# Will this change to a Trainium2 kernel pass its check?

The kernel runs 3 model parts in a row (opt350, modernb, gemma1b) on the 8 cores of one Trainium2 chip. It is written with Tile and Bass and kept as a source tree under src/, which a build step joins into one file. The check builds it, runs it in the instruction-level simulator with the race detector on, and compares the outputs with a reference. The source before the change passes.

## The change

~~~diff
--- a/src/common/arena.py
+++ b/src/common/arena.py
@@ -10,8 +10,8 @@
     "mid": (BASE + 40 * K, 16 * K),
     "eastmid": (BASE + 10 * K, 46 * K),
     "up": (BASE + 56 * K, 32 * K),
-    "down": (BASE + 88 * K, 33536),
-    "west": (BASE + 88 * K + 33536, 83 * K - 33536),
+    "down": (BASE + 88 * K, 27 * K),
+    "west": (BASE + 115 * K, 56 * K),
     "act": (BASE + 171 * K, 36 * K),
 }
 class Arena:
--- a/src/gemma1b/layer.py
+++ b/src/gemma1b/layer.py
@@ -15,7 +15,6 @@
 Gelu = mybir.ActivationFunctionType.Gelu_apprx_tanh
 def begin(cx, g):
     plan.load_gain(cx, g)
-    cx.pool.tick(cx.pool.eng.memset(g.pad, 0.0))
     g.shared = shares(cx, g)
 def keys(cx, g, s, after):
     g.staged[s] = cx.stream.load(*plan.cache(cx, "k", s, g.kst[s][:]), after=after)
@@ -30,6 +29,7 @@
     modernb_plan.load(cx, m, 3, [sent])
     values(cx, g, 1, [t.wo_free])
     g.w.update(cx.stream.run(plan.projections(cx, g, ("wv",)), after=[t.up_free], who=ZERO))
+    plan.mlp_load(cx, g, "wgate", [t.down_free], OTHERS, 0, WITH_MODERNB)
 def clear(cx, g, t):
     cache.clear_values(cx, g, [t.wo_free])
 def attention_weights(cx, g, m, t, sent):
@@ -37,9 +37,13 @@
     g.w.update(cx.stream.run(plan.projections(cx, g, ("wk", "wq")), after=[t.down_free], who=ZERO))
     values(cx, g, 0, g.keys_turned)
     g.w["wo"] = cx.stream.load(*plan.rows(cx, "w_o", g.wo[:]), after=[m.kv_used])
+    plan.mlp_load(cx, g, "wgate", [], OTHERS, WITH_MODERNB)
+WITH_MODERNB = 2
+AHEAD = 5
 def mlp_weights(cx, g, m):
-    for name, after in (("wgate", m.up_free), ("wup", m.up_free), ("wdown", m.picked)):
-        plan.mlp_load(cx, g, name, [after], OTHERS)
+    for who in (ZERO, OTHERS):
+        plan.mlp_load(cx, g, "wup", [m.up_free], who)
+    plan.mlp_load(cx, g, "wdown", [m.picked], OTHERS, 0, AHEAD)
 def small(cx, g):
     cache.clear_new(cx, g)
     g.weighted = factor_weights(cx, g)
@@ -48,7 +52,7 @@
     with section(cx, "gemma1b_tokens"):
         projected = project_tokens(cx, g, g.w, m.y1T, [m.picked])
         marks = heads(cx, g, m.y1T, projected)
-        for name in ("wgate", "wup", "wdown"):
+        for name in ("wgate", "wdown"):
             plan.mlp_load(cx, g, name, [marks[0]], ZERO)
 def attention(cx, g):
     with section(cx, "gemma1b_attention"):
@@ -63,7 +67,7 @@
         shifted = att.peak(cx, g, duo, full)
         mix = att.weigh(cx, g, r, duo, shifted, [value, *g.values])
         load_table(cx, Gelu)
-        project(cx, g, g.w, [mix])
+        plan.mlp_load(cx, g, "wdown", [project(cx, g, g.w, [mix])], OTHERS, AHEAD, 8)
         choose(cx, g)
         warm(cx, 12, cx.ring.peek(cx.pe))
 def feed(cx, g):
--- a/src/gemma1b/plan.py
+++ b/src/gemma1b/plan.py
@@ -10,9 +10,8 @@
     t.kT = m.place("g_kT", "east", 0, [128, OWN, 2, BLK, 128])
     t.kst = [m.place(f"g_kst{s}", "eastmid", 17408 + 8704 * s, [128, BLK, E]) for s in range(OWN)]
     t.v = m.place("g_v", "eastmid", 26112, [128, OWN, BLK + 1, E])
-    mlp = lambda lo: cx.down[:, lo:lo + KT * HID].rearrange("p (j c) -> p j c", j=KT)
-    t.wgate, t.wup = mlp(0), mlp(KT * HID)
-    t.pad = cx.down[:, 13824:2 * KT * HID]
+    mlp = lambda tile: tile[:, 0:KT * HID].rearrange("p (j c) -> p j c", j=KT)
+    t.wgate, t.wup = mlp(cx.up), mlp(cx.down)
     t.wdown = cx.low[0:HALF, 0:8 * D].rearrange("p (a n) -> p a n", a=8)
     view = lambda lo, n: cx.up[:, lo:lo + KT * n].rearrange("p (j c) -> p j c", j=KT)
     t.wk, t.wv, t.wq = view(0, E), view(KT * E, E), view(2 * KT * E, 1024)
@@ -98,18 +97,17 @@
         src = cx.ins["gemma1b_g_m2"][q * OUT4:(q + 1) * OUT4].unsqueeze(0).to_broadcast([32, OUT4])
         cx.sp.eng.dma_start(out=t.gain4[32 * q:32 * q + 32, :], in_=src).then_inc(cx.gain_sem, 16)
     t.gain_in = (cx.gain_sem, 64)
-def mlp_load(cx, t, name, after, who):
+def mlp_load(cx, t, name, after, who, lo=0, hi=9):
     tile, src = getattr(t, name), cx.ins[f"gemma1b_w_{name[1:]}"]
     first, n = (FF - ZERO_HID, ZERO_HID) if who == ZERO else ((cx.sp.pid + 6) % 7 * HID, HID)
     if name != "wdown":
-        w = src[:, bass.ds(first, n)].rearrange("(a p) n -> p a n", p=128)
-        parts = [(tile[:, :, 0:n], w)]
+        parts = [(tile[:, lo:hi, 0:n], src[:, bass.ds(first, n)].rearrange("(a p) n -> p a n", p=128)[:, lo:hi, :])]
     else:
         full = n // HALF
-        parts = [(tile[:, 0:full, :], src[bass.ds(first, full * HALF), :].rearrange("(a p) n -> p a n", p=HALF))]
-        if n % HALF:
-            rest = src[first + full * HALF:first + n, :].unsqueeze(1)
-            parts.append((tile[0:n % HALF, full:full + 1, :], rest))
+        w = src[bass.ds(first, full * HALF), :].rearrange("(a p) n -> p a n", p=HALF)
+        parts = [(tile[:, lo:min(hi, full), :], w[:, lo:min(hi, full), :])]
+        if n % HALF and hi > full:
+            parts.append((tile[0:n % HALF, full:full + 1, :], src[first + full * HALF:first + n, :].unsqueeze(1)))
     for dst, w in parts:
         t.w[name] = t.w.get(name, []) + cx.stream.load(dst, w, after, who)
 
--- a/src/modernb/plan.py
+++ b/src/modernb/plan.py
@@ -8,7 +8,7 @@
     t.wv = m.place("m_wv", "west", 9216, [128, KT, D])
     t.wq = m.place("m_wq", "west", 18432, [128, KT, D])
     view = lambda tile, lo, tiles, n: tile[:, lo:lo + tiles * n].rearrange("p (j c) -> p j c", j=tiles)
-    cx.down = m.place("down", "down", 0, [128, 16704])
+    cx.down = m.place("down", "down", 0, [128, 2 * KT * FF])
     cx.low = m.place("low", "west", 27648, [128, (KT + HT) * D])
     t.wo, t.wdown = view(cx.low, 0, KT, D), view(cx.low, KT * D, HT, D)
     t.wgate, t.wup = view(cx.down, 0, KT, FF), view(cx.down, KT * FF, KT, FF)
--- a/src/opt350/layer.py
+++ b/src/opt350/layer.py
@@ -51,7 +51,7 @@
     with section(cx, "opt350_up_own", cx.sp, by_lanes=[t.hidT]):
         cx.pe.see(*t.x1)
         t.hid_own = hidden_own(cx, t, t.w)
-        loads(t.hid_own[-1])
+        loads(t.hid_own[3])
 def peers(cx, t, idle):
     with section(cx, "opt350_peers", by_lanes=[t.hidT]):
         idle()
--- a/src/opt350/project.py
+++ b/src/opt350/project.py
@@ -17,7 +17,8 @@
     for n in (0, 1):
         cut = slice(n * 512, (n + 1) * 512)
         last = pe.eng.matmul(acc[0:OWN, cut], lhsT=cx.ident[0:OWN, 0:OWN], rhs=t.xown[:, cut], start=False, stop=False)
-    return pe.tick(last)
+        mark = mark if n else pe.tick(last)
+    return mark
 def out_projection(cx, t, w, acc):
     pe = cx.pe
     pe.see(w["wo"])
~~~

## Review

The change moves arena sections, weight tiles and load waits. In what order does the gemma1b layer load its weights, and which marks guard each load before the change?

~~~text
$ cat -n src/gemma1b/layer.py | sed -n '1,77p'
1	from concourse import mybir
2	from src.common.section import section
3	from src.common.ahead import load_table, warm
4	from src.common.stream import OTHERS, ZERO
5	from src.gemma1b import attention as att
6	from src.gemma1b import cache, plan
7	from src.gemma1b.finish import finish, residual
8	from src.gemma1b.heads import heads, new_value
9	from src.gemma1b.heads import project as project_tokens
10	from src.gemma1b.heads import weights as factor_weights
11	from src.gemma1b.mlp import choose, down, hidden, shares
12	from src.gemma1b.project import project
13	from src.modernb import plan as modernb_plan
14	Exp = mybir.ActivationFunctionType.Exp
15	Gelu = mybir.ActivationFunctionType.Gelu_apprx_tanh
16	def begin(cx, g):
17	    plan.load_gain(cx, g)
18	    cx.pool.tick(cx.pool.eng.memset(g.pad, 0.0))
19	    g.shared = shares(cx, g)
20	def keys(cx, g, s, after):
21	    g.staged[s] = cx.stream.load(*plan.cache(cx, "k", s, g.kst[s][:]), after=after)
22	def values(cx, g, s, after=()):
23	    g.values += cx.stream.load(*plan.cache(cx, "v", s, g.v[:, s, 0:17, :]), after=after)
24	def turn_waiting(cx, g):
25	    cache.turn_keys(cx, g, cx.dve)
26	def turn_norming(cx, g):
27	    for _ in range(4):
28	        cache.turn_keys(cx, g, cx.act, cx.act)
29	def key_weights(cx, g, m, t, sent):
30	    modernb_plan.load(cx, m, 3, [sent])
31	    values(cx, g, 1, [t.wo_free])
32	    g.w.update(cx.stream.run(plan.projections(cx, g, ("wv",)), after=[t.up_free], who=ZERO))
33	def clear(cx, g, t):
34	    cache.clear_values(cx, g, [t.wo_free])
35	def attention_weights(cx, g, m, t, sent):
36	    modernb_plan.load(cx, m, 4, [sent])
37	    g.w.update(cx.stream.run(plan.projections(cx, g, ("wk", "wq")), after=[t.down_free], who=ZERO))
38	    values(cx, g, 0, g.keys_turned)
39	    g.w["wo"] = cx.stream.load(*plan.rows(cx, "w_o", g.wo[:]), after=[m.kv_used])
40	def mlp_weights(cx, g, m):
41	    for name, after in (("wgate", m.up_free), ("wup", m.up_free), ("wdown", m.picked)):
42	        plan.mlp_load(cx, g, name, [after], OTHERS)
43	def small(cx, g):
44	    cache.clear_new(cx, g)
45	    g.weighted = factor_weights(cx, g)
46	    cache.gains(cx, g)
47	def tokens(cx, g, m):
48	    with section(cx, "gemma1b_tokens"):
49	        projected = project_tokens(cx, g, g.w, m.y1T, [m.picked])
50	        marks = heads(cx, g, m.y1T, projected)
51	        for name in ("wgate", "wup", "wdown"):
52	            plan.mlp_load(cx, g, name, [marks[0]], ZERO)
53	def attention(cx, g):
54	    with section(cx, "gemma1b_attention"):
55	        load_table(cx, Exp)
56	        q = g.got[:, 0:16].rearrange("p (f h c) -> p f h c", f=2, h=4)
57	        k, v = (g.got[:, at:at + 4].rearrange("p (f c) -> p f c", f=2) for at in (16, 20))
58	        x = g.got[:, 24:36].rearrange("p (j c) -> p j c", j=6)
59	        cx.dve.tick(cx.dve.eng.tensor_copy(g.x[:, 0:6, :], x))
60	        cx.dve.tick(cx.dve.eng.tensor_copy(g.x[:, 6:9, :], x[:, 0:3, :]))
61	        r, duo, full = att.scores(cx, g, q, k, g.keys_turned)
62	        value = new_value(cx, g, v, [])
63	        shifted = att.peak(cx, g, duo, full)
64	        mix = att.weigh(cx, g, r, duo, shifted, [value, *g.values])
65	        load_table(cx, Gelu)
66	        project(cx, g, g.w, [mix])
67	        choose(cx, g)
68	        warm(cx, 12, cx.ring.peek(cx.pe))
69	def feed(cx, g):
70	    with section(cx, "gemma1b_mlp"):
71	        down(cx, g, g.w, [hidden(cx, g, g.w)])
72	        cx.sp.see(g.w["wdown"])
73	def last(cx, g):
74	    with section(cx, "gemma1b_residual"):
75	        rest = residual(cx, g)
76	    with section(cx, "gemma1b_finish"):
77	        finish(cx, g, rest)
~~~

The change moves wgate and wup in gemma1b/plan.py. Which offsets do the gemma1b tiles have in the sections?

~~~text
$ cat -n src/gemma1b/plan.py | sed -n '1,80p'
1	from types import SimpleNamespace
2	from concourse import bass
3	from src.common.arena import F32
4	from src.common.stream import ZERO
5	from src.gemma1b.config import BLK, D, E, FF, HALF, HID, HID4, KT, OUT4, OWN, TOK, ZERO_HID
6	SMALL = 4608
7	def place(cx):
8	    m = cx.mem
9	    t = SimpleNamespace(w={}, turned_keys=0, keys_turned=[], staged={}, values=[])
10	    t.kT = m.place("g_kT", "east", 0, [128, OWN, 2, BLK, 128])
11	    t.kst = [m.place(f"g_kst{s}", "eastmid", 17408 + 8704 * s, [128, BLK, E]) for s in range(OWN)]
12	    t.v = m.place("g_v", "eastmid", 26112, [128, OWN, BLK + 1, E])
13	    mlp = lambda lo: cx.down[:, lo:lo + KT * HID].rearrange("p (j c) -> p j c", j=KT)
14	    t.wgate, t.wup = mlp(0), mlp(KT * HID)
15	    t.pad = cx.down[:, 13824:2 * KT * HID]
16	    t.wdown = cx.low[0:HALF, 0:8 * D].rearrange("p (a n) -> p a n", a=8)
17	    view = lambda lo, n: cx.up[:, lo:lo + KT * n].rearrange("p (j c) -> p j c", j=KT)
18	    t.wk, t.wv, t.wq = view(0, E), view(KT * E, E), view(2 * KT * E, 1024)
19	    t.wo = m.place("g_wo", "west", 0, [128, 8, D])
20	    t.mine = m.place("g_mine", "west", 50688, [HALF, 2, 4, 32])
21	    t.some = m.place("g_some", "west", 51200, [128, 8], F32)
22	    t.other = m.place("g_other", "west", 51232, [128, 1], F32)
23	    t.gain4 = m.place("g_gain4", "const", 2432, [128, OUT4])
24	    at = SMALL
25	    def small(name, shape, dtype=F32):
26	        nonlocal at
27	        size = (4 if dtype is F32 else 2)
28	        for n in shape[1:]:
29	            size *= n
30	        out = m.place(f"g_{name}", "act", at, shape, dtype)
31	        at += -(-size // 32) * 32
32	        return out
33	    bf = cx.ones.dtype
34	    t.pack = small("pack", [128, 8, 36], bf)
35	    t.got = small("got", [128, 36], bf)
36	    t.xq = small("xq", [128, KT, TOK], bf)
37	    t.xsq = small("xsq", [128, KT, TOK])
38	    t.xsum = small("xsum", [128, TOK])
39	    t.xsum6 = small("xsum6", [128, 6, TOK])
40	    t.part6 = small("part6", [128, 6, TOK])
41	    t.parts6 = small("parts6", [96, 3])
42	    t.ms6 = small("ms6", [96, 1])
43	    t.rstd6 = small("rstd6", [96, 1])
44	    t.diag6 = small("diag6", [96, 96])
45	    t.sq6 = small("sq6", [128, 6, 2, TOK])
46	    t.gain = small("gain", [128, 4, KT])
47	    t.gqk = small("gqk", [128, 5, 2])
48	    t.tail = small("tail", [1, 128], bf)
49	    t.x = small("x", [128, KT, OWN])
50	    t.xg1 = small("xg1", [128, KT, OWN])
51	    t.sq = small("sq", [128, KT, OWN])
52	    t.part2 = small("part2", [128, OWN], bf)
53	    t.ms2 = small("ms2", [128, OWN])
54	    t.rstd2 = small("rstd2", [128, OWN])
55	    t.vraw = small("vraw", [128, 2, TOK])
56	    t.qk = small("qk", [128, 5, 2, TOK])
57	    t.turn = small("turn", [128, 5, 2, TOK])
58	    t.turned = small("turned", [128, 5, 2, TOK])
59	    t.peak = small("peak", [128, 8])
60	    t.top = small("top", [8, 1])
61	    t.tops = small("tops", [8, OWN, BLK + 1, 4])
62	    t.pT = small("pT", [128, OWN, BLK + 1, 4], bf)
63	    t.sums = small("sums", [128, 8])
64	    t.rsum = small("rsum", [128, 8])
65	    t.mixT = small("mixT", [128, 8, OWN], bf)
66	    t.y = small("y", [128, KT, OWN])
67	    t.x2 = small("x2", [128, KT, OWN])
68	    t.x2all = small("x2all", [128, 8, KT, OWN])
69	    t.sq2 = small("sq2", [128, 8, KT, OWN])
70	    t.xg = small("xg", [128, KT, 32], bf)
71	    t.part4 = small("part4", [128, 32])
72	    t.high = small("high", [128, KT, 32], bf)
73	    t.low = small("low", [128, KT, 32], bf)
74	    t.ms4 = small("ms4", [128, 1])
75	    t.rstd4 = small("rstd4", [128, 1])
76	    t.sumsq = small("sumsq", [128, 1])
77	    t.gelu = small("gelu", [128, HID4], bf)
78	    t.hid = small("hid", [128, HID4], bf)
79	    t.hidT = small("hidT", [HALF, 2, 128], bf)
80	    t.part_out = small("part_out", [128, OUT4], bf)
~~~

The layer imports OTHERS and ZERO from common/stream.py. How does the stream queue a load, wait for its after marks and count semaphores?

~~~text
$ cat -n src/common/stream.py | sed -n '1,50p'
1	RING = 16
2	FULL = (7 << 18, 1 << 18)
3	START = (6 << 18, 1 << 19)
4	RUN = 8192
5	ZERO, OTHERS = ("zero",), ("others",)
6	ALL = ZERO + OTHERS
7	def cuts(n, parts):
8	    at = [n * i // parts for i in range(parts + 1)]
9	    return list(zip(at, at[1:]))
10	class Stream:
11	    def __init__(self, tc, lane):
12	        self.lane = lane
13	        self.ring = [tc.alloc_semaphore(f"stream{i}") for i in range(RING)]
14	        self.used = [()] * RING
15	        self.count = 0
16	        self.flying = []
17	        self.limit, self.size = START
18	    def load(self, dst, src, after=(), who=ALL):
19	        self.lane.see(*after)
20	        if dst.shape[0] > 16 and dst.shape[0] % 16:
21	            even = dst.shape[0] - dst.shape[0] % 16
22	            return [mark for cut in (slice(0, even), slice(even, dst.shape[0])) for mark in self.load(dst[cut], src[cut], (), who)]
23	        if len(dst.shape) == 2:
24	            return [self.piece(dst, src, 2 * dst.shape[0] * dst.shape[1], who)]
25	        rows, tiles, width = dst.shape
26	        marks = []
27	        for left, right in cuts(width, -(-2 * width // RUN)):
28	            size = 2 * rows * tiles * (right - left)
29	            for lo, hi in cuts(tiles, min(-(-size // self.size), tiles)):
30	                piece = (dst[:, lo:hi, left:right], src[:, lo:hi, left:right])
31	                marks.append(self.piece(*piece, size * (hi - lo) // tiles, who))
32	        return marks
33	    def piece(self, dst, src, size, who=ALL):
34	        turn, slot = divmod(self.count, RING)
35	        sem = self.ring[slot]
36	        self.lane.see(*self.used[slot])
37	        self.flying = [x for x in self.flying if x[0] not in self.used[slot]]
38	        while any(sum(n for _, n, cores in self.flying if core in cores) + size > self.limit for core in who):
39	            mark = next(mark for mark, _, cores in self.flying if set(cores) & set(who))
40	            self.lane.see(mark)
41	            self.flying = [x for x in self.flying if x[0] != mark]
42	        cond = None if who == ALL else self.lane.pid == 0 if who == ZERO else self.lane.pid != 0
43	        self.lane.eng.dma_start(out=dst, in_=src, cond=cond, max_dma_last_dim=RUN).then_inc(sem, 16)
44	        self.count += 1
45	        mark = (sem, 16 * (turn + 1))
46	        self.used[slot] = (mark,)
47	        self.flying.append((mark, size, who))
48	        return mark
49	    def run(self, loads, after=(), who=ALL):
50	        return {name: self.load(dst, src, after, who) for name, (dst, src) in loads.items()}
~~~

The change also resizes cx.down in modernb/plan.py. Which tiles lie in the down and west sections there?

~~~text
$ cat -n src/modernb/plan.py | sed -n '1,68p'
1	from types import SimpleNamespace
2	from src.common.arena import F32
3	from src.modernb.config import D, EDGE, FF, HALF, HT, KT, OWN, WIN
4	def place(cx):
5	    m = cx.mem
6	    t = SimpleNamespace(w={})
7	    t.wk = m.place("m_wk", "west", 0, [128, KT, D])
8	    t.wv = m.place("m_wv", "west", 9216, [128, KT, D])
9	    t.wq = m.place("m_wq", "west", 18432, [128, KT, D])
10	    view = lambda tile, lo, tiles, n: tile[:, lo:lo + tiles * n].rearrange("p (j c) -> p j c", j=tiles)
11	    cx.down = m.place("down", "down", 0, [128, 16704])
12	    cx.low = m.place("low", "west", 27648, [128, (KT + HT) * D])
13	    t.wo, t.wdown = view(cx.low, 0, KT, D), view(cx.low, KT * D, HT, D)
14	    t.wgate, t.wup = view(cx.down, 0, KT, FF), view(cx.down, KT * FF, KT, FF)
15	    t.mask = m.place("m_mask", "const", 7488, [128, WIN])
16	    t.maskT = m.place("m_maskT", "const", 7840, [HALF, 2, OWN])
17	    t.sel = m.place("m_sel", "const", 8032, [12, KT, HALF])
18	    t.cosT = m.place("m_cosT", "const", 9088, [128, OWN], F32)
19	    t.sinT = m.place("m_sinT", "const", 9280, [128, OWN], F32)
20	    t.rot = m.place("m_rot", "const", 9472, [128, 128])
21	    t.sign = m.place("m_sign", "const", 9728, [128, 1], F32)
22	    t.kv = [m.place(f"m_kv{i}", "act", 17408 + 1280 * i, [128, 2 * KT, (EDGE, OWN, OWN, EDGE)[i]]) for i in range(4)]
23	    t.first = m.place("m_first", "act", 15360, [128, 2 * KT, EDGE])
24	    t.last = m.place("m_last", "act", 15872, [128, 2 * KT, EDGE])
25	    t.h = m.place("m_h", "act", 0, [96, D])
26	    t.hT = m.place("m_hT", "act", 1536, [128, KT, OWN])
27	    t.kb = m.place("m_kb", "act", 2112, [128, KT, OWN])
28	    t.k1 = m.place("m_k1", "act", 2688, [128, KT, OWN], F32)
29	    t.k2 = m.place("m_k2", "act", 3840, [128, KT, OWN], F32)
30	    t.qb = m.place("m_qb", "act", 4992, [128, KT, OWN])
31	    t.q1 = m.place("m_q1", "act", 5568, [128, KT, OWN], F32)
32	    t.q2 = m.place("m_q2", "act", 6720, [128, KT, OWN], F32)
33	    t.mine = m.place("m_mine", "act", 7936, [128, 2 * KT, OWN])
34	    t.qT = m.place("m_qT", "act", 9088, [128, KT, OWN])
35	    t.win = m.place("m_win", "act", 9728, [128, 2 * KT, WIN])
36	    t.turns = m.place("m_turns", "act", 34880, [16, 2, 3, 128])
37	    t.turnrows = m.place("m_turnrows", "act", 36416, [16, 2, 96])
38	    t.v = m.place("m_v", "act", 31 * 1024, [HALF, 2, 12, 65])
39	    t.pT = m.place("m_pT", "act", 22528, [HALF, 12 * 96 + 64])
40	    t.mix = m.place("m_mix", "act", 24960, [128, KT, 64])
41	    t.mixT = m.place("m_mixT", "act", 25728, [128, KT, OWN])
42	    t.neg = m.place("m_neg", "act", 14080, [128, KT], F32)
43	    t.shift = m.place("m_shift", "act", 14112, [128, KT, 2])
44	    t.aug = m.place("m_aug", "act", 27712, [12, 2, KT, OWN])
45	    t.rsum = m.place("m_rsum", "act", 14080, [128, KT], F32)
46	    t.xT = m.place("m_xT", "act", 26752, [128, KT, OWN])
47	    t.c = m.place("m_c", "act", 25216, [128, KT, OWN], F32)
48	    t.cg = m.place("m_cg", "act", 3840, [128, KT, OWN], F32)
49	    t.vb = m.place("m_vb", "act", 2112, [128, KT, OWN])
50	    t.sqb = m.place("m_sqb", "act", 2688, [128, KT, OWN])
51	    t.ms = m.place("m_ms", "act", 27328, [OWN, 1], F32)
52	    t.rstd = m.place("m_rstd", "act", 27360, [OWN, 1], F32)
53	    t.diag = m.place("m_diag", "act", 27392, [OWN, OWN], F32)
54	    t.h2T = m.place("m_h2T", "act", 28576, [128, KT, OWN])
55	    t.gelu = m.place("m_gelu", "act", 27712, [128, HT, OWN])
56	    t.hidT = m.place("m_hidT", "act", 0, [128, HT, OWN])
57	    t.y1 = m.place("m_y1", "act", 1024, [OWN, D])
58	    t.y1T = m.place("m_y1T", "act", 2560, [128, KT, 16])
59	    t.yT = m.place("m_yT", "act", 29152, [128, KT, OWN])
60	    m.expose(*t.kv, t.first, t.last, t.mine, t.y1)
61	    return t
62	BATCHES = ((("wk", 0, 3),), (("wk", 3, 6), ("wv", 0, 6), ("wq", 0, 2)), (("wq", 2, 6), ("wgate", 0, 4)),
63	           (("wgate", 4, 6), ("wup", 0, 6)), (("wo", 0, 6), ("wdown", 0, 9),))
64	def load(cx, t, batch, after=()):
65	    for name, lo, hi in BATCHES[batch]:
66	        src = cx.ins[f"modernb_w_{name[1:]}"][:, :].rearrange("(j p) n -> p j n", p=128)
67	        t.w[name] = t.w.get(name, []) + cx.stream.load(getattr(t, name)[:, lo:hi, :], src[:, lo:hi, :], after)
68	        after = ()
~~~

plan.py places cx.down as [128, 16704] and cx.low at west 27648; in the stream, SP waits for the after marks, for the last mark of the ring slot and, at the byte limit, for flying transfers. Which values do KT, HID, ZERO_HID, HALF and FF of gemma1b have?

~~~text
$ cat -n src/gemma1b/config.py | sed -n '1,16p'
1	D, TOK, HEADS, E, PAST, FF = 1152, 16, 4, 256, 2176, 6912
2	CORES = 8
3	OWN = TOK // CORES
4	KT = D // 128
5	BLK = PAST // 128
6	HID = 928
7	ZERO_HID = FF - 7 * HID
8	HID4 = HID // 4
9	HALF = HID4 // 2
10	OUT4 = D // 4
11	EPS = 1e-6
12	SCALE = 0.0625
13	ALL = ("core_a", "core_b", "hbm")
14	SHARDS = {
15	    "gemma1b_k_past": (ALL, None, None, None), "gemma1b_v_past": (ALL, None, None, None),
16	}
~~~

The modernb views use FF, HT and KT of modernb/config.py. Which values give the size of the down tile 2 * KT * FF and of cx.low?

~~~text
$ cat -n src/modernb/config.py | sed -n '1,13p'
1	D, TOK, HEADS, E, FF = 768, 384, 12, 64, 1152
2	CORES = 8
3	OWN = TOK // CORES
4	KT = D // 128
5	HT = FF // 128
6	REACH = 64
7	EDGE = REACH - OWN
8	WIN = OWN + 2 * REACH
9	HALF = WIN // 2
10	EPS = 1e-5
11	SCALE = 0.125
12	ALL = ("core_a", "core_b", "hbm")
13	SHARDS = {"modernb_cos": (ALL, None), "modernb_sin": (ALL, None)}
~~~

The change resizes the down and west sections in the arena. How are sections, bounds and overlaps handled in common/arena.py?

~~~text
$ cat -n src/common/arena.py | sed -n '1,40p'
1	from concourse import mybir
2	BF = mybir.dt.bfloat16
3	F32 = mybir.dt.float32
4	SIZE = {BF: 2, F32: 4}
5	K = 1024
6	BASE = 16896
7	SPANS = {
8	    "const": (BASE, 10 * K),
9	    "east": (BASE + 10 * K, 30 * K),
10	    "mid": (BASE + 40 * K, 16 * K),
11	    "eastmid": (BASE + 10 * K, 46 * K),
12	    "up": (BASE + 56 * K, 32 * K),
13	    "down": (BASE + 88 * K, 33536),
14	    "west": (BASE + 88 * K + 33536, 83 * K - 33536),
15	    "act": (BASE + 171 * K, 36 * K),
16	}
17	class Arena:
18	    def __init__(self, nc):
19	        self.nc = nc
20	        self.placed, self.bytes, self.exposed = {}, {}, []
21	        self.duos = [nc.alloc_psum_tensor(f"duo{i}", [128, 1024], F32) for i in range(4)]
22	    def place(self, name, span, at, shape, dtype=BF):
23	        first, room = SPANS[span]
24	        size = SIZE[dtype]
25	        for n in shape[1:]:
26	            size *= n
27	        assert at % 32 == 0 and at + size <= room, (name, at, size, room)
28	        t = self.nc.alloc_sbuf_tensor_at(name, list(shape), dtype, offset=first + at)
29	        self.placed[name] = t
30	        self.bytes[t.name] = (first + at, first + at + size)
31	        return t
32	    def expose(self, *tensors):
33	        self.exposed += [self.bytes[t.name] for t in tensors]
34	    def private(self, t):
35	        if t.name not in self.bytes:
36	            return True
37	        lo, hi = self.bytes[t.name]
38	        return all(hi <= a or b <= lo for a, b in self.exposed)
39	    def tensors(self):
40	        return [*self.placed.values(), *self.duos]
~~~

The new wgate and wup are read by the gemma1b mlp. Which columns and rows do its matmuls read, and does any read depend on the removed zero pad?

~~~text
$ cat -n src/gemma1b/mlp.py | sed -n '1,77p'
1	from concourse import bass, mybir
2	from src.common.rings import as_bf16
3	from src.gemma1b.config import D, EPS, HALF, HID4, KT, OUT4, OWN, TOK, ZERO_HID
4	from src.gemma1b.rms import sum_squares
5	ALU = mybir.AluOpType
6	Gelu = mybir.ActivationFunctionType.Gelu_apprx_tanh
7	QUARTERS = [(q, slice(32 * q, 32 * q + 32)) for q in range(4)]
8	def tokens(tile):
9	    return tile[:, :, 0:TOK].rearrange("p j (r c) -> p r j c", r=8)
10	def scaled(cx, t):
11	    dve = cx.dve
12	    gain = t.gain[:, 2, :].unsqueeze(1).unsqueeze(3).to_broadcast([128, 8, KT, OWN])
13	    return dve.tick(dve.eng.tensor_tensor(tokens(t.xg), t.x2all[:], gain, ALU.mult))
14	def factor(cx, t, cell, left, right, *ready):
15	    pe, dve, pool = cx.pe, cx.dve, cx.pool
16	    pe.see(*ready)
17	    for _, rows in QUARTERS:
18	        last = pe.eng.matmul(cell[rows, :], lhsT=left, rhs=right, start=True, stop=True)
19	    dve.see(pe.tick(last))
20	    pool.see(dve.tick(dve.eng.tensor_scalar(t.ms4[:], cell, 1.0 / D, EPS, op0=ALU.mult, op1=ALU.add)))
21	    return pool.tick(pool.eng.tensor_tensor(t.rstd4[:], t.ms4[:], cx.mhalf[:, 0:1], ALU.pow))
22	def shares(cx, t):
23	    pool = cx.pool
24	    for tile, value in ((t.mine, 1.0), (t.some, 1.0)):
25	        pool.do(pool.eng.memset(tile[:], value))
26	    pool.do(pool.eng.memset(t.some[:, 0:1], 0.0))
27	    return pool.do(pool.eng.affine_select(t.mine[:], t.mine[:], pattern=[[-HALF, 2], [-HID4, 4], [0, 32]], compare_op=ALU.is_ge,
28	                                          fill=0.0, base=ZERO_HID - 1, channel_multiplier=-1))
29	def choose(cx, t):
30	    dve = cx.dve
31	    dve.see(t.shared)
32	    dve.do(dve.eng.tensor_copy(t.other[:], t.some[:, bass.ds(dve.pid, 1)]))
33	    dve.tick(dve.eng.tensor_scalar(t.mine[:], t.mine[:], t.other[0:HALF, 0:1], None, op0=ALU.max))
34	def hidden(cx, t, w):
35	    pe, act, dve, ring = cx.pe, cx.act, cx.dve, cx.ring
36	    pe.see(scaled(cx, t))
37	    mark = sum_squares(cx, t.x2all[:], t.sq2[:], t.sq2[:].rearrange("p r j c -> p r c j"),
38	                       t.part4[:, 0:TOK].rearrange("p (r c) -> p r c", r=8), [])
39	    r, duo = ring.take(pe)
40	    s, side = ring.take(pe)
41	    full = []
42	    for b, name in ((0, "wgate"), (1, "wup")):
43	        pe.see(w[name])
44	        for j in range(KT):
45	            for q, rows in QUARTERS:
46	                last = pe.eng.matmul(duo[rows, b * 512:b * 512 + HID4], lhsT=t.xg[:, j, :],
47	                                     rhs=getattr(t, name)[:, j, q * HID4:(q + 1) * HID4], start=j == 0, stop=j == KT - 1)
48	            if b == 0 and j == 3:
49	                rstd = factor(cx, t, side[:, 0:1], t.part4[:], cx.ones32[:, 0:1], mark)
50	        full.append(pe.tick(last))
51	    act.see(rstd, full[0])
52	    gelu = act.tick(act.eng.activation(t.gelu[:], duo[:, 0:HID4], Gelu, scale=t.rstd4[:, 0:1]))
53	    dve.see(rstd, full[1], gelu)
54	    hid = dve.tick(dve.eng.scalar_tensor_tensor(t.hid[:], duo[:, 512:512 + HID4], t.rstd4[:, 0:1], t.gelu[:], op0=ALU.mult,
55	                                                op1=ALU.mult))
56	    ring.give(r, gelu, hid)
57	    pe.see(hid)
58	    bank = as_bf16(side)[0:HALF, 1024:1024 + 256]
59	    for c in (0, 1):
60	        last = pe.eng.transpose(bank[:, c * 128:(c + 1) * 128], t.hid[:, c * HALF:(c + 1) * HALF], cx.ident[:])
61	    dve.see(pe.tick(last))
62	    mark = dve.tick(dve.eng.tensor_tensor(t.hidT[:].rearrange("p c q -> p (c q)"), bank, t.mine[:].rearrange("p c q t -> p (c q t)"),
63	                                          ALU.mult))
64	    ring.give(s, mark)
65	    return mark
66	def down(cx, t, w, ready):
67	    pe, dve, ring = cx.pe, cx.dve, cx.ring
68	    pe.see(w["wdown"], *ready)
69	    r, duo = ring.take(pe)
70	    for a in range(8):
71	        for q, rows in QUARTERS:
72	            last = pe.eng.matmul(duo[rows, 0:OUT4], lhsT=t.hidT[:, a % 2, 32 * (a // 2):32 * (a // 2) + 32],
73	                                 rhs=t.wdown[:, a, q * OUT4:(q + 1) * OUT4], start=a == 0, stop=a == 7)
74	    dve.see(pe.tick(last))
75	    mark = dve.tick(dve.eng.tensor_copy(t.part_out[:], duo[:, 0:OUT4]))
76	    ring.give(r, mark)
77	    return mark
~~~

With HID 928 and KT 9 wgate and wup have 8352 columns each, and the new wgate overlaps wk, wv and part of wq in cx.up. Does the token projection read cx.up on every core, which marks does it wait for, and what is marks[0]?

~~~text
$ cat -n src/gemma1b/heads.py | sed -n '1,80p'
1	from concourse import mybir
2	from src.common.consts import column
3	from src.common.matmul import standing
4	from src.gemma1b.config import BLK, D, E, EPS, OWN, TOK
5	ALU = mybir.AluOpType
6	X = mybir.AxisListType.X
7	Square = mybir.ActivationFunctionType.Square
8	N = 6 * TOK
9	def weights(cx, t):
10	    pool = cx.pool
11	    for i, (v, qk) in enumerate(((0.0, 1.0 / E), (1.0 / D, EPS / D), (EPS, EPS * EPS))):
12	        pool.do(pool.eng.memset(t.parts6[0:N, i:i + 1], qk))
13	        pool.do(pool.eng.memset(t.parts6[0:TOK, i:i + 1], v))
14	    return pool.last()
15	def project(cx, t, w, y1T, ready):
16	    pe, dve, ring = cx.pe, cx.dve, cx.ring
17	    dve.see(t.weighted, *ready)
18	    gain = lambda lo, hi: t.gain[:, 0, lo:hi].unsqueeze(2).to_broadcast([128, hi - lo, TOK])
19	    dve.tick(dve.eng.tensor_tensor(t.xq[:, 0:6, :], y1T[:], gain(0, 6), ALU.mult))
20	    pe.see(dve.tick(dve.eng.tensor_tensor(t.xq[:, 6:9, :], y1T[:, 0:3, :], gain(6, 9), ALU.mult)))
21	    r, duo = ring.take(pe)
22	    col = 0
23	    for name, tiles in (("wv", 2), ("wq", 8), ("wk", 2)):
24	        pe.see(w[name])
25	        full = standing(cx, duo[:, col:], getattr(t, name), t.xq, tiles, TOK)
26	        col += tiles * TOK
27	    dve.tick(dve.eng.tensor_tensor(t.xsq[:, 0:6, :], y1T[:], y1T[:], ALU.mult))
28	    dve.do(dve.eng.tensor_tensor(t.xsq[:, 6:9, :], y1T[:, 0:3, :], y1T[:, 0:3, :], ALU.mult))
29	    dve.do(dve.eng.tensor_reduce(t.xsum[:], t.xsq[:].rearrange("p j c -> p c j"), X, ALU.add))
30	    summed = dve.tick(dve.eng.tensor_copy(t.xsum6[:], t.xsum[:].unsqueeze(1).to_broadcast([128, 6, TOK])))
31	    return r, duo, full, summed
32	def heads(cx, t, y1T, projected):
33	    pe, act, dve, pool, ring = cx.pe, cx.act, cx.dve, cx.pool, cx.ring
34	    r, duo, full, summed = projected
35	    raw = duo[:, 0:2 * N].rearrange("p (h f c) -> p h f c", h=6, f=2)
36	    act.see(full)
37	    squared = act.tick(act.eng.activation(t.sq6[:], raw, Square))
38	    by_core = lambda x: x.rearrange("p a (r c) -> p a r c", r=8)
39	    x = t.pack[:, :, 24:36].rearrange("p r (j c) -> p j r c", j=6)
40	    read = act.tick(act.eng.copy(t.vraw[:], raw[:, 0]))
41	    copied = act.tick(act.eng.copy(x, by_core(y1T[:])))
42	    s, cells = ring.take(pe)
43	    pe.see(summed)
44	    dve.see(pe.tick(pe.eng.matmul(cells[0:N, 0:1], lhsT=t.xsum6[:].rearrange("p h c -> p (h c)"), rhs=cx.ones32[:, 0:1],
45	                                  start=True, stop=True)))
46	    dve.tick(dve.eng.tensor_scalar(t.ms6[:], cells[0:N, 0:1], t.parts6[0:N, 1:2], t.parts6[0:N, 2:3], op0=ALU.mult, op1=ALU.add))
47	    dve.see(squared)
48	    part = dve.tick(dve.eng.tensor_reduce(t.part6[:], t.sq6[:].rearrange("p h f c -> p h c f"), X, ALU.add))
49	    dve.see(read)
50	    qk = raw[:, 1:6]
51	    gain = t.gqk[:].unsqueeze(3).to_broadcast([128, 5, 2, TOK])
52	    dve.do(dve.eng.tensor_tensor(t.qk[:], qk, gain, ALU.mult))
53	    pe.see(part)
54	    sums = pe.tick(pe.eng.matmul(cells[0:N, 512:513], lhsT=t.part6[:].rearrange("p h c -> p (h c)"), rhs=cx.ones32[:, 0:1],
55	                                 start=True, stop=True))
56	    dve.see(sums)
57	    pool.see(dve.tick(dve.eng.tensor_scalar(t.ms6[:], cells[0:N, 512:513], t.parts6[0:N, 0:1], t.ms6[:], op0=ALU.mult, op1=ALU.add)))
58	    factor = pool.tick(pool.eng.tensor_tensor(t.rstd6[:], t.ms6[:], cx.mhalf[0:N, 0:1], ALU.pow))
59	    dve.do(dve.eng.tensor_scalar_mul(t.turn[:], t.qk[:], column(cx, "gemma1b_sin")))
60	    cos = column(cx, "gemma1b_cos")
61	    dve.tick(dve.eng.scalar_tensor_tensor(t.turned[:, :, 0, :], t.qk[:, :, 0, :], cos, t.turn[:, :, 1, :],
62	                                          op0=ALU.mult, op1=ALU.subtract))
63	    dve.tick(dve.eng.scalar_tensor_tensor(t.turned[:, :, 1, :], t.qk[:, :, 1, :], cos, t.turn[:, :, 0, :],
64	                                          op0=ALU.mult, op1=ALU.add))
65	    dve.see(factor)
66	    pe.see(dve.tick(dve.eng.tensor_scalar_mul(t.diag6[:], cx.ident32[0:N, 0:N], t.rstd6[:, 0:1])))
67	    dve.see(pe.tick(pe.eng.matmul(cells[:, 0:N], lhsT=cx.ones32[0:N, :], rhs=t.diag6[:], start=True, stop=True)))
68	    wide = by_core(cells[:, 0:N].rearrange("p (h c) -> p h c", h=6))
69	    for f in (0, 1):
70	        out = t.pack[:, :, 8 * f:8 * f + 8].rearrange("p r (h c) -> p h r c", h=4)
71	        dve.tick(dve.eng.tensor_tensor(out, by_core(t.turned[:, 0:4, f, :]), wide[:, 1:5], ALU.mult))
72	    last = []
73	    dve.see(copied)
74	    for at, src, h in ((16, t.turned[:, 4, :, :], 5), (20, t.vraw, 0)):
75	        out = t.pack[:, :, at:at + 4].rearrange("p r (f c) -> p f r c", f=2)
76	        factor = wide[:, h].unsqueeze(1).to_broadcast([128, 2, 8, OWN])
77	        last.append(dve.tick(dve.eng.tensor_tensor(out, by_core(src[:]), factor, ALU.mult)))
78	    ring.give(r, last[1], copied)
79	    ring.give(s, last[1])
80	    return last[1], copied
~~~

The token projection runs inside a section. How do sections, by_lanes and apart treat marks that cross lanes?

~~~text
$ cat -n src/common/section.py | sed -n '1,36p'
1	from contextlib import contextmanager
2	def names_in(instructions):
3	    aps = [getattr(a, "bass_ap", None) for i in instructions for a in (*i.ins, *i.outs)]
4	    return {ap.tensor.name for ap in aps if ap is not None}
5	class Open:
6	    def __init__(self, cx, closer):
7	        self.cx, self.closer, self.done, self.count = cx, closer, {}, 0
8	    def close(self, tensors):
9	        self.closer.eng.wait_ge(*self.closer.last()).then_inc(self.cx.fin, 1)
10	        self.count += 1
11	        return self.set(self.count, tensors)
12	    def set(self, count, tensors):
13	        self.done[(self.cx.fin, count)] = [t[:] for t in tensors]
14	        return count
15	    def free(self, marks, *tensors):
16	        self.closer.see(*marks)
17	        self.close(tensors)
18	@contextmanager
19	def section(cx, name, closer=None, by_lanes=(), apart=()):
20	    nc, closer = cx.nc, closer or cx.pool
21	    cx.in_order()
22	    before = {i.name for i in nc.all_instructions()}
23	    state = Open(cx, closer)
24	    with cx.tc.tile_critical(name=name, done=state.done):
25	        entered = state.close([])
26	        yield state
27	        for lane in cx.lanes:
28	            if lane is not closer and lane.n and lane not in apart:
29	                closer.see(lane.last())
30	        seen = names_in(i for i in nc.all_instructions() if i.name not in before)
31	        early = {ap.tensor.name for aps in state.done.values() for ap in aps}
32	        late = [t for t in cx.mem.tensors() if t.name in seen - early]
33	        private = {t.name for t in late if cx.mem.private(t)} | {t.name for t in by_lanes}
34	        state.set(entered, [t for t in late if t.name in private])
35	        state.close([t for t in late if t.name not in private])
36	    cx.in_order()
~~~

heads.py lines 23 to 25 issue the wv, wq and wk matmuls with no test of the core, each name after a wait for w[name]; line 20 makes PE wait for the DVE mark of xq before them. Does standing in common/matmul.py add any condition or wait for its reads of cx.up?

~~~text
$ cat -n src/common/matmul.py | sed -n '1,9p'
1	def standing(cx, out, w, x, tiles, n, first=0):
2	    pe = cx.pe
3	    deep = x.shape[1]
4	    for i in range(tiles):
5	        at = (first + i) * 128
6	        for j in range(deep):
7	            last = pe.eng.matmul(out[:, i * n:(i + 1) * n], lhsT=w[:, j, at:at + 128], rhs=x[:, j], start=j == 0,
8	                                 stop=j == deep - 1)
9	    return pe.tick(last)
~~~

standing only issues matmuls. gemma1b/plan.py lines 81 to 114 were not shown yet, and they hold projections and mlp_load. Do wk, wv and wq load whole tiles under ZERO while project_tokens reads them on each core?

~~~text
$ cat -n src/gemma1b/plan.py | sed -n '81,114p'
81	    t.parts = small("parts", [128, D], bf)
82	    t.sum8 = small("sum8", [128, 32], bf)
83	    t.sum4 = small("sum4", [128, 32])
84	    t.squares = small("squares", [128, OUT4], bf)
85	    t.yg = small("yg", [128, OUT4])
86	    t.y2 = small("y2", [128, OUT4], bf)
87	    assert at <= 26176, at
88	    m.expose(t.pack, t.got, t.x2, t.x2all, t.part_out, t.parts, t.y2)
89	    return t
90	def cache(cx, name, s, tile):
91	    return (tile, cx.ins[f"gemma1b_{name}_past"][s, 0, :, :].rearrange("(p b) e -> p b e", b=BLK))
92	def rows(cx, name, tile):
93	    return (tile, cx.ins[f"gemma1b_{name}"][:, :].rearrange("(j p) n -> p j n", p=128))
94	def projections(cx, t, names):
95	    return {n: rows(cx, f"w_{n[1:]}", getattr(t, n)[:]) for n in names}
96	def load_gain(cx, t):
97	    for q in range(4):
98	        src = cx.ins["gemma1b_g_m2"][q * OUT4:(q + 1) * OUT4].unsqueeze(0).to_broadcast([32, OUT4])
99	        cx.sp.eng.dma_start(out=t.gain4[32 * q:32 * q + 32, :], in_=src).then_inc(cx.gain_sem, 16)
100	    t.gain_in = (cx.gain_sem, 64)
101	def mlp_load(cx, t, name, after, who):
102	    tile, src = getattr(t, name), cx.ins[f"gemma1b_w_{name[1:]}"]
103	    first, n = (FF - ZERO_HID, ZERO_HID) if who == ZERO else ((cx.sp.pid + 6) % 7 * HID, HID)
104	    if name != "wdown":
105	        w = src[:, bass.ds(first, n)].rearrange("(a p) n -> p a n", p=128)
106	        parts = [(tile[:, :, 0:n], w)]
107	    else:
108	        full = n // HALF
109	        parts = [(tile[:, 0:full, :], src[bass.ds(first, full * HALF), :].rearrange("(a p) n -> p a n", p=HALF))]
110	        if n % HALF:
111	            rest = src[first + full * HALF:first + n, :].unsqueeze(1)
112	            parts.append((tile[0:n % HALF, full:full + 1, :], rest))
113	    for dst, w in parts:
114	        t.w[name] = t.w.get(name, []) + cx.stream.load(dst, w, after, who)
~~~

Is the order missing between those PE reads on cores 1 to 7 and the new wgate transfers reported by the check?

## Verdict

1. The change puts gemma1b wgate (9*928 = 8352 columns) into cx.up, where wk has columns 0 to 2303, wv 2304 to 4607 and wq 4608 to 13823. wup stays in cx.down.
2. Before, both lay in cx.down, loaded after m.up_free on OTHERS and after marks[0] on ZERO, so neither wrote over the projection weights.
3. Now attention_weights loads wgate tiles 2 to 8 (columns 1856 to 8351) on OTHERS behind t.down_free and m.kv_used. That does not order the token projection, which comes later.
4. gemma1b/heads.py lines 23 to 25 read wv, wq and wk on each core, with no core test, although cx.stream.run loads them for ZERO. On cores 1 to 7 PE waits for w["wv"], w["wq"], w["wk"] and for the DVE mark of xq; it is DVE that waits for m.picked. wgate tiles 0 and 1 are issued in key_weights after wv, tiles 2 to 8 after wk, wq and w_o, and PE first sees w["wgate"] in mlp.hidden. section.py line 28 adds no sp wait in the sections between. On core 0 marks[0] closes the overlap.
5. Pad: wup lies in columns that modernb weights fill, so removal is safe.
6. Arena: 2*6*1152*2 = 27648 bytes fit 27K, and west ends at 51236 of 57344.
7. Heaviest risk: DMA writes and PE reads of cx.up on cores 1 to 7 are unordered, so a data race fires.

Forecast: data race.

## The check

~~~text
tile_stack_opt350_modernb_gemma1b.py: 49 modules, 2359 lines
E   concourse.bass_interp.WorkerRaceCondition: Worker process crashed during simulation: 2 (exit code 1), 3 (exit code 1), 4 (exit code 1), 5 (exit code 1), 6 (exit code 1), 7 (exit code 1), 8 (exit code 1)
E   Worker 2 raised bass_rust.RaceCondition: Single-core race (core 1)
E   READ(timed_kernel/up_110) without proper synchronization with prior op WRITE(timed_kernel/up_110) that updates stream10 to 128, but this READ only waited on stream10 >= 96. The prior op is SDMA packets on HWDGE queue of SP (qSPDynamicHW) engines 0,1,2,3,4,5,6,7,8,9,10,11,12,13,14,15 (#123 on engine 0).
E   Prior Instruction I-7696 :  SP DMACopy out=[dt.bfloat16@timed_kernel/up_110_set+1856:[[16384, 128], [1, 928]], R64[SP_bcreg0_lo:SP_bcreg0_hi]] in=[dt.bfloat16@gemma1b_w_gate_set:R[SP_tmp_20544][[6912, 128], [1, 928]], R64[SP_bcreg0_lo:SP_bcreg0_hi]] queue=qSPDynamicHW mode=Copy oob_is_err=False cce_op=AluOpType.bypass single_packet=False ant_dge_precooked=True  update:S[stream10]+=16 layer=timed_kernel
E   Current Instruction I-9245 :  PE Matmult wait:S[stream2]>=96 out=[dt.float32@duo1_set:[[1024, 128], [1, 16]]] in=[dt.bfloat16@timed_kernel/g_xq_211_set:[[144, 128], [1, 16]], dt.bfloat16@timed_kernel/up_110_set+2304:[[16384, 128], [1, 128]]] start_tensor_calc=True stop_tensor_calc=False tile_size=(128, 128) tile_position=(0, 0)  layer=timed_kernel
E   Prior WRITE AP: PhysicalAccessPattern(ap=[[16384, 128], [1, 928]], offset=1856, dtype=dt.bfloat16, dynamic_ap_info=None, memref='timed_kernel/up_110', memsetref='timed_kernel/up_110_set', shape_register=None, bass_ap=None)
E   Current READ AP: PhysicalAccessPattern(ap=[[16384, 128], [1, 128]], offset=2304, dtype=dt.bfloat16, dynamic_ap_info=None, memref='timed_kernel/up_110', memsetref='timed_kernel/up_110_set', shape_register=None, bass_ap=None)
E   Shadow view of prior WRITE:1264
E   Shadow view of current READ:716
E   Prior Instruction Traceback:
E     File "test_sim_stack_opt350_modernb_gemma1b.py", line 1161, in test_tile_stack_opt350_modernb_gemma1b
E       _rtest()
E     File "test_sim_stack_opt350_modernb_gemma1b.py", line 867, in test_tile_stack_opt350_modernb_gemma1b
E       _ret = tile_stack_opt350_modernb_gemma1b_kernel(tc, ins, outs)
E     File "src/main.py:8, in tile_stack_opt350_modernb_gemma1b_kernel
E       schedule__run(tc, ins, outs)
E     File "src/schedule.py:61, in schedule__run
E       modernb_layer__queries(cx, m, lambda sent: gemma1b_layer__attention_weights(cx, g, m, t, sent))
E     File "src/modernb/layer.py:43, in modernb_layer__queries
E       loads(m.q_used)
E     File "src/schedule.py:61, in <lambda>
E       modernb_layer__queries(cx, m, lambda sent: gemma1b_layer__attention_weights(cx, g, m, t, sent))
E     File "src/gemma1b/layer.py:40, in gemma1b_layer__attention_weights
E       gemma1b_plan__mlp_load(cx, g, "wgate", [], common_stream__OTHERS, gemma1b_layer__WITH_MODERNB)
E     File "src/gemma1b/plan.py:112, in gemma1b_plan__mlp_load
E       t.w[name] = t.w.get(name, []) + cx.stream.load(dst, w, after, who)
E     File "src/common/stream.py:31, in load
E       marks.append(self.piece(*piece, size * (hi - lo) // tiles, who))
E     File "src/common/stream.py:43, in piece
E       self.lane.eng.dma_start(out=dst, in_=src, cond=cond, max_dma_last_dim=common_stream__RUN).then_inc(sem, 16)
E   Current Instruction Traceback:
E     File "test_sim_stack_opt350_modernb_gemma1b.py", line 1161, in test_tile_stack_opt350_modernb_gemma1b
E       _rtest()
E     File "test_sim_stack_opt350_modernb_gemma1b.py", line 867, in test_tile_stack_opt350_modernb_gemma1b
E       _ret = tile_stack_opt350_modernb_gemma1b_kernel(tc, ins, outs)
E     File "src/main.py:8, in tile_stack_opt350_modernb_gemma1b_kernel
E       schedule__run(tc, ins, outs)
E     File "src/schedule.py:70, in schedule__run
E       gemma1b_layer__tokens(cx, g, m)
E     File "src/gemma1b/layer.py:53, in gemma1b_layer__tokens
...
E     File "src/common/matmul.py:7, in common_matmul__standing
E       last = pe.eng.matmul(out[:, i * n:(i + 1) * n], lhsT=w[:, j, at:at + 128], rhs=x[:, j], start=j == 0,
E   caused by RuntimeError: in instruction I-9245: OpDebugInfo(OpDebugInfoData { op_name: None, tensorizer_id: None, filename: Some("tile_stack_opt350_modernb_gemma1b.py"), lineno: Some(703), bass_funcname: Some("common_matmul__standing"), kernel_name: Some("test_tile_stack_opt350_modernb_gemma1b:timed_kernel"), 
E   (The other workers' errors are in this exception's `raised`, and on stderr.)
1 failed
~~~

## Finding the cause

The output confirms the missing order: worker 2 reports an SP write of up, issued at gemma1b/layer.py line 40, against a PE read at column 2304 in the token projection. Does a PE wait for the wgate marks before that projection remove the race, and does the rest of the change then pass?

The message names up on core 1. The DMA I-7696, issued by attention_weights at src/gemma1b/layer.py line 40, writes columns 1856 to 2783, which is wgate tile 2, and raises stream10 to 128. The PE matmul I-9245, reached from tokens at line 53 through standing, reads from column 2304, the start of wv, while PE had waited for stream10 >= 96 at most. heads.py lines 23 to 25 issue the wv, wq and wk matmuls on every core, although on cores 1 to 7 these weights are not loaded and the result is not sent. The change moved wgate from cx.down to cx.up and loads its tiles for those cores before the projection, with no mark of them in front of it. PE first waits for wgate in mlp.hidden.

~~~diff
--- a/src/gemma1b/layer.py
+++ b/src/gemma1b/layer.py
@@ -50,6 +50,7 @@
     cache.gains(cx, g)
 def tokens(cx, g, m):
     with section(cx, "gemma1b_tokens"):
+        cx.pe.see(g.w["wgate"])
         projected = project_tokens(cx, g, g.w, m.y1T, [m.picked])
         marks = heads(cx, g, m.y1T, projected)
         for name in ("wgate", "wdown"):
~~~

PE waits for the marks of the early wgate transfers before it reads cx.up, and SP issues them without waiting for the token projection, so no cycle is expected. The race on up should be gone, and the kernel likely passes with the early loads kept.

~~~text
tile_stack_opt350_modernb_gemma1b.py: 49 modules, 2360 lines
Relative error of output 0 in the simulator: 3.932e-03
Relative error of output 1 in the simulator: 6.187e-03
Relative error of output 2 in the simulator: 8.826e-03
1 passed
~~~

## Why

The change moves gemma1b's wgate from cx.down to cx.up, over wk, wv and part of wq, and attention_weights loads its tiles 2 to 8 on cores 1 to 7. src/gemma1b/heads.py issues the wv, wq and wk matmuls on every core, though those weights load with who=ZERO. The first run raised RaceCondition on core 1: the SP write from column 1856 of up raises stream10 to 128, while the PE read from column 2304 had waited for stream10 >= 96. With cx.pe.see(g.w["wgate"]) before project_tokens, the only edit, the check passed. With wgate loaded, before the token projection, into columns of cx.up which that projection reads on every core, the check failed without a PE wait for those loads ahead of the projection and passed with it.

Read before the verdict: src/gemma1b/layer.py:1-77, src/gemma1b/plan.py:1-80, src/common/stream.py:1-50, src/modernb/plan.py:1-68, src/gemma1b/config.py:1-16, src/modernb/config.py:1-13, src/common/arena.py:1-40, src/gemma1b/mlp.py:1-77, src/gemma1b/heads.py:1-80, src/common/section.py:1-36, src/common/matmul.py:1-9, src/gemma1b/plan.py:81-114.
